# Will this change to a Trainium2 kernel pass its check?

The kernel runs 3 model parts in a row (mamba780, stable3, mt5d) on the 8 cores of one Trainium2 chip. It is written with Tile and Bass and kept as a source tree under src/, which a build step joins into one file. The check builds it, runs it in the instruction-level simulator with the race detector on, and compares the outputs with a reference. The source before the change passes.

## The change

~~~diff
--- a/src/common/exchange.py
+++ b/src/common/exchange.py
@@ -9,10 +9,8 @@
     def send(self, mine):
         cc = self.handle
         cc.remote_dma_broadcast_einops(self.every, mine, remote_sem=cc.sems[0], repeat="R p f -> S p R f")
-        trigger = cc.last_trigger
         cc.wait_inc(cc.sems[0], ARRIVALS, acquire=[self.every])
         self.block.__exit__(None, None, None)
-        return trigger
 def gather(k, every, mine):
-    return Gather(k, every).send(mine)
+    Gather(k, every).send(mine)
 
--- a/src/common/stream.py
+++ b/src/common/stream.py
@@ -4,8 +4,8 @@
     def __init__(self, k, lists):
         self.k, self.waiting = k, [load for loads in lists for load in loads]
         self.held = None
-    def hold(self, trigger):
-        self.held = trigger
+    def hold(self, arrived):
+        self.held = arrived
     def reach(self, stage):
         order, rows = self.k.arena.order, self.k.arena.rows
         later = []
@@ -14,7 +14,7 @@
                 piece = PIECE if name.startswith("s_") else None
                 load = self.k.nc.sync.dma_start(out=self.k[name][index], in_=source, max_dma_last_dim=piece)
                 if self.held is not None:
-                    follow(self.k, load, self.held, "bulk load after a send")
+                    follow(self.k, load, self.held, "bulk load after a gather")
                     self.held = None
             else:
                 later.append((name, index, source))
--- a/src/mamba780/norm.py
+++ b/src/mamba780/norm.py
@@ -4,7 +4,7 @@
 from src.mamba780.config import CC, CH, D, EPS, HEADS, KC, T, TAPS, UC
 def vectors(k):
     nc = k.nc
-    ps = k.bank(6, (P, 3 * HEADS), F32, "m_ps_vec")
+    ps = k.bank(3, (P, 3 * HEADS), F32, "m_ps_vec")
     pe.chain(k, ps[:], [(k["ones"][:1, :], k["m_small"][:])])
     nc.vector.tensor_copy(k["m_vec"][:], ps[:])
     for half in range(2):
--- a/src/mamba780/outproj.py
+++ b/src/mamba780/outproj.py
@@ -7,11 +7,12 @@
     return exchange.Gather(k, k["m_all"][:].bitcast(F32))
 def project(k, gather):
     nc, every = k.nc, k["m_all"]
-    k.stream.hold(gather.send(k["m_pack"][:].bitcast(F32)))
+    gather.send(k["m_pack"][:].bitcast(F32))
     nc.scalar.preload_act_table_set("natural_log_exp_and_others")
     pe.warm(k, 1, k["m_pack"][:, :CH], WARM)
     total = k["m_rms"][:]
-    nc.vector.tensor_reduce(out=total, in_=every[:].bitcast(F32)[:, :, CH // 2], axis=AX.X, op=ALU.add)
+    arrived = nc.vector.tensor_reduce(out=total, in_=every[:].bitcast(F32)[:, :, CH // 2], axis=AX.X, op=ALU.add)
+    k.stream.hold(arrived)
     inverse_root(k, total, total, 1.0 / INNER, EPS)
     ps = k.bank(0, (P, OUT), F32, "m_ps_out")
     pe.chain(k, ps[:], [(every[:, r, c * T : (c + 1) * T], k["m_wo"][:, r * CC + c, :]) for r in range(8) for c in range(CC)])
@@ -21,7 +22,6 @@
     for n, (a, b) in enumerate(PARTS):
         nc.vector.bn_stats(out=stat[:, 6 * n : 6 * n + 6], in_=out[:, a:b])
 def hand_over(k, every):
-    send = exchange.gather(k, every[:].bitcast(F32), k["m_out"][:].bitcast(F32))
-    k.stream.hold(send)
-    k.nc.sync.dma_start(out=k.outs[0][:, :].rearrange("p (r n) -> p r n", r=8), in_=every[:, :, :OUT])
+    exchange.gather(k, every[:].bitcast(F32), k["m_out"][:].bitcast(F32))
+    k.nc.gpsimd.dma_start(out=k.outs[0][:, :].rearrange("p (r n) -> p r n", r=8), in_=every[:, :, :OUT])
 
--- a/src/mamba780/plan.py
+++ b/src/mamba780/plan.py
@@ -3,10 +3,10 @@
 ROWS = [
     ("m_x", (P, D), BF16, "boot", "mamba_norm"),
     ("m_xs", (P, OUT), BF16, "boot", "mamba_out"),
-    ("m_small", (1, 3 * HEADS), BF16, "boot", "mamba_norm"),
+    ("m_small", (1, 3 * HEADS), BF16, "boot", "mamba_in"),
     ("m_ga", (P, KC), BF16, "boot", "mamba_norm"),
-    ("m_go", (CC, P), BF16, "boot", "mamba_norm"),
-    ("m_taps", (TAPS, UC * P), BF16, "boot", "mamba_norm"),
+    ("m_go", (CC, P), BF16, "boot", "mamba_in"),
+    ("m_taps", (TAPS, UC * P), BF16, "boot", "mamba_in"),
     ("m_wdt", (P, KC, HEADS), BF16, "boot", "mamba_in"),
     ("m_wu", (P, KC, UC * P), BF16, "boot", "mamba_in"),
     ("m_wz", (P, KC, CH), BF16, "boot", "mamba_in"),
@@ -17,9 +17,9 @@
     ("m_ht", (P, KC, T), BF16, "mamba_norm", "mamba_in"),
     ("m_vec", (P, 3 * HEADS), F32, "mamba_norm", "mamba_decay"),
     ("m_gcol", (P, CC), F32, "mamba_norm", "mamba_mix"),
-    ("m_tcol", (P, UC, TAPS), BF16, "mamba_norm", "mamba_norm"),
+    ("m_tcol", (P, UC, TAPS), BF16, "mamba_norm", "mamba_in"),
     ("m_diag", (P, UC, TAPS, P), BF16, "mamba_norm", "mamba_conv"),
-    ("m_scol", (P, CC), F32, "mamba_norm", "mamba_norm"),
+    ("m_scol", (P, CC), F32, "mamba_norm", "mamba_in"),
     ("m_sdiag", (P, CC, P), BF16, "mamba_norm", "mamba_mix"),
     ("m_ut", (P, UC, T + 4), BF16, "boot", "mamba_conv"),
     ("m_gate", (P, CC, T), F32, "mamba_in", "mamba_mix"),
--- a/src/schedule.py
+++ b/src/schedule.py
@@ -18,10 +18,10 @@
     pe.warm(k, 7, k["ones"][:], 36)
     gather = mamba_out.open_gather(k)
     k.enter("mamba_norm")
-    mamba_norm.vectors(k)
     mamba_norm.norm(k)
     k.enter("mamba_in")
     dt = inproj.steps(k)
+    mamba_norm.vectors(k)
     k.enter("mamba_decay")
     decay.step_sizes(k, dt)
     decay.fades(k)
@@ -39,8 +39,8 @@
     mamba_out.hand_over(k, k["s_y0"])
 def stable(k):
     stable_norm.vectors(k)
+    stable_norm.norm(k)
     k.enter("stable_norm")
-    stable_norm.norm(k)
     stable_norm.plain_row(k)
     k.enter("stable_qkv")
     qkv.residual(k)
--- a/src/stable3/config.py
+++ b/src/stable3/config.py
@@ -12,7 +12,7 @@
 EPS = 1e-6
 GROUP = 8
 OCTETS = 16
-FOLD = (1, 2)
+RUN = 10
 HALF = 64
 VALUES = OCTETS * GROUP * E + 64
 SHARDS = {
--- a/src/stable3/norm.py
+++ b/src/stable3/norm.py
@@ -19,7 +19,7 @@
     nc, stat, mean = k.nc, k["s_stat"], k["s_mean"]
     sent = k["s_y0"][:].bitcast(F32)[:, :, OUT // 2 :].rearrange("p r (n s) -> p r n s", n=2)
     parts = stat[:, :16].rearrange("p (r n) s -> p r n s", n=2)
-    nc.vector.tensor_copy(parts, sent)
+    k.stream.hold(nc.vector.tensor_copy(parts, sent))
     nc.vector.tensor_copy(stat[:, 16:], stat[:, :11])
     nc.vector.bn_aggr(out=mean[:, :2], in_=stat[:])
     inverse_root(k, mean[:, 2:3], mean[:, 1:2], 1.0, EPS)
--- a/src/stable3/outproj.py
+++ b/src/stable3/outproj.py
@@ -12,5 +12,5 @@
     exchange.gather(k, k["s_every"][:], k["s_out"][:])
 def store(k):
     every = k["s_every"]
-    k.nc.sync.dma_start(out=k.outs[1][:, :], in_=every[:].rearrange("p r n -> p (r n)"))
+    k.nc.gpsimd.dma_start(out=k.outs[1][:, :], in_=every[:].rearrange("p r n -> p (r n)"))
 
--- a/src/stable3/plan.py
+++ b/src/stable3/plan.py
@@ -1,6 +1,6 @@
 from src.common.base import BF16, F32, P, at
 from src.mamba780.config import SLOT
-from src.stable3.config import B, CH, D, E, FOLD, GROUP, HALF, HEADS, KC, OCTETS, S, TILES, TURN, VALUES, WIDE
+from src.stable3.config import B, CH, D, E, GROUP, HALF, HEADS, KC, OCTETS, S, TILES, TURN, VALUES, WIDE
 ROWS = [
     ("s_y0", (P, 8, SLOT), BF16, "mamba_hand", "stable_norm"),
     ("s_x2", (P, D), BF16, "stable_norm", "stable_qkv"),
@@ -8,16 +8,16 @@
     ("s_turn", (1, 2 * TURN), BF16, "boot", "stable_norm"),
     ("s_wq", (P, KC, CH), BF16, "boot", "stable_pairs"),
     ("s_wk", (P, KC, CH), BF16, "mamba_hand", "stable_t0"),
-    ("s_wv", (P, KC, CH), BF16, "mamba_hand", "stable_t0"),
+    ("s_wv", (P, KC, CH), BF16, "stable_norm", "stable_t0"),
     *((f"s_k{t}{a}", (P, HALF, E), BF16, "stable_norm", f"stable_t{t}") for t in range(TILES) for a in range(2)),
     *((f"s_v{t}", (P, VALUES), BF16, "stable_norm" if t < 2 else "stable_t1", f"stable_t{t}") for t in range(TILES)),
     ("s_wo", (E, 32, CH), BF16, "stable_t1", "stable_out"),
     ("s_gb", (P, 2, KC), F32, "mamba_norm", "stable_norm"),
     ("s_cs", (P, 2, 2 * TURN), F32, "mamba_norm", "stable_t0"),
-    ("s_stat", (P, 27, 6), F32, "stable_norm", "stable_norm"),
-    ("s_mean", (P, 4), F32, "stable_norm", "stable_norm"),
-    ("s_xn", (P, WIDE), BF16, "stable_norm", "stable_norm"),
-    ("s_ht", (P, KC, B), BF16, "stable_norm", "stable_t0"),
+    ("s_stat", (P, 27, 6), F32, "mamba_hand", "stable_norm"),
+    ("s_mean", (P, 4), F32, "mamba_hand", "stable_norm"),
+    ("s_xn", (P, WIDE), BF16, "mamba_hand", "stable_norm"),
+    ("s_ht", (P, KC, B), BF16, "mamba_hand", "stable_t0"),
     ("s_qkv", (B, 3, CH), BF16, "stable_pairs", "stable_t0"),
     ("s_res", (B, CH), BF16, "stable_qkv", "stable_out"),
     ("s_rot", (P, 2, TILES, 2 * TURN), F32, "stable_pairs", "stable_t0"),
@@ -26,7 +26,7 @@
     ("s_vn", (P, TILES, E), F32, "stable_t0", "stable_t2"),
     ("s_new", (P, TILES), F32, "stable_t0", "stable_t2"),
     *((f"s_prod{a}", (P, HALF, E), BF16, "stable_pairs", "stable_t2") for a in range(2)),
-    *((f"s_flat{a}", (P, E // FOLD[a], HALF), BF16, "stable_t0", "stable_t2") for a in range(2)),
+    ("s_s", (P, TILES, S), F32, "stable_t0", "stable_t2"),
     ("s_soft", (P, TILES, 8), F32, "stable_t0", "stable_t2"),
     ("s_p", (P, TILES, S), BF16, "stable_t0", "stable_t2"),
     *((f"s_{n}{a}", (P, GROUP, P), BF16, "stable_t0", "stable_t2") for n in ("pm", "pt") for a in range(2)),
--- a/src/stable3/qkv.py
+++ b/src/stable3/qkv.py
@@ -5,11 +5,11 @@
     pid = k.pid("sync")
     k.nc.sync.dma_start(out=k["s_res"][:], in_=k["s_x2"][FIRST : FIRST + B, ds(pid * CH, CH)])
 def project(k, n):
-    ps = k.bank(n, (B, CH), F32, "s_ps_qkv")
+    ps = k.bank(n + 1, (B, CH), F32, "s_ps_qkv")
     pe.chain(k, ps[:], [(k["s_ht"][:, c, :], k["s_w" + "qkv"[n]][:, c, :]) for c in range(KC)])
     k.nc.scalar.copy(k["s_qkv"][:, n, :], ps[:])
 def pairs(k, first, count):
-    ps = k.bank(3, (P, TILES, 512), F32, "s_ps_pair")
+    ps = k.bank(4, (P, TILES, 512), F32, "s_ps_pair")
     row = ps[:, :, : count * E].rearrange("p t (n e) -> p t n e", e=E)
     for t in range(TILES):
         pe.chain(k, row[:, t], [(k["pick"][:, t, h, :], k["s_qkv"][:, first : first + count, h * E : (h + 1) * E]) for h in range(HEADS)])
--- a/src/stable3/scores.py
+++ b/src/stable3/scores.py
@@ -1,23 +1,24 @@
 from src.common import pe
 from src.common.base import ALU, AX, F32, FN, P, spread
-from src.stable3.config import E, FOLD, HALF, S, SCALE
+from src.stable3.config import E, HALF, RUN, SCALE
 def scores(k, t):
     nc = k.nc
-    ps = k.bank(6, (P, S), F32, "s_ps_s")
     q = spread(k["s_q"][:, t, :], 1, HALF)
     for a in range(2):
-        prod, flat = k[f"s_prod{a}"], k[f"s_flat{a}"]
+        prod = k[f"s_prod{a}"]
         nc.vector.tensor_tensor(out=prod[:], in0=k[f"s_k{t}{a}"][:], in1=q, op=ALU.mult)
-        n = E
-        for _ in range(FOLD[a] - 1):
-            n //= 2
-            nc.vector.tensor_tensor(out=prod[:, :, :n], in0=prod[:, :, :n], in1=prod[:, :, n : 2 * n], op=ALU.add)
-        nc.scalar.copy(flat[:].rearrange("p e s -> p s e"), prod[:, :, :n])
-        pe.chain(k, ps[:, a * HALF : (a + 1) * HALF], [(k["ident"][:], flat[:, e, :]) for e in range(n)], first=a == 0)
-    return ps
+        ps = k.bank(2 * a, (P, 2, 512), F32, "s_ps_s")
+        part = HALF // 2
+        for g in range(2):
+            rows = prod[:, g * part : (g + 1) * part]
+            out = ps[:, g, : part * RUN].rearrange("p (s e) -> p s e", e=RUN)
+            pe.chain(k, out, [(k["ident"][:], rows[:, :, e : e + RUN]) for e in range(0, E, RUN)])
+        sums = k["s_s"][:, t, a * HALF : (a + 1) * HALF].rearrange("p (g s) -> p g s", g=2)
+        nc.vector.tensor_reduce(out=sums, in_=ps[:, :, : part * RUN].rearrange("p g (s e) -> p g s e", e=RUN), axis=AX.X, op=ALU.add)
+    return k["s_s"][:, t, :]
 def softmax(k, t, s):
     nc, soft = k.nc, k["s_soft"][:, t]
-    s, new = s[:], k["s_new"][:, t : t + 1]
+    new = k["s_new"][:, t : t + 1]
     top, shift, total, fresh = (soft[:, n : n + 1] for n in range(4))
     nc.vector.tensor_reduce(out=top, in_=s, axis=AX.X, op=ALU.max)
     nc.vector.tensor_scalar(out=shift, in0=top, scalar1=new, scalar2=-SCALE, op0=ALU.max, op1=ALU.mult)
--- a/src/stable3/values.py
+++ b/src/stable3/values.py
@@ -10,7 +10,7 @@
     out = pm[:].rearrange("m i (g p) -> m i g p", g=GROUP)
     nc.vector.tensor_scalar(out=k["s_p"][:, t, :], in0=k["s_p"][:, t, :], scalar1=inverse, scalar2=None, op0=ALU.mult)
     nc.vector.tensor_tensor(out=out, in0=spread(p, 2, GROUP), in1=mask, op=ALU.mult)
-    ps = k.bank(t % 2, (P, GROUP, P), BF16, "s_ps_pt")
+    ps = k.bank(4 + t % 2, (P, GROUP, P), BF16, "s_ps_pt")
     for i in range(GROUP):
         pe.flip(k, ps[:, i, :], pm[:, i, :])
     nc.scalar.copy(k[f"s_pt{t % 2}"][:], ps[:])
~~~

## Review

The diff moves vectors() in src/schedule.py behind inproj.steps, gives its PSUM tile bank 3, and shifts other bank numbers in qkv.py, scores.py and values.py. Which banks do the k.bank calls in src/ take, and where is bank defined?

~~~text
$ grep -rnE '\bbank\(|def (enter|bank|pid|reach|follow|chain|flip|warm)\b' src
src/stable3/norm.py:8:    g = k.bank(6, (P, 2 * KC), BF16, "s_ps_g")
src/stable3/norm.py:11:    ps = k.bank(6, (P, 2 * TURN), F32, "s_ps_turn")
src/stable3/norm.py:34:        ps = k.bank(bank, (P, b - a, P), BF16, "s_ps_ht")
src/stable3/values.py:13:    ps = k.bank(t % 2, (P, GROUP, P), BF16, "s_ps_pt")
src/stable3/outproj.py:8:    ps = k.bank(0, (B, CH), F32, "s_ps_out")
src/stable3/scores.py:6:    ps = k.bank(6, (P, S), F32, "s_ps_s")
src/stable3/qkv.py:8:    ps = k.bank(n, (B, CH), F32, "s_ps_qkv")
src/stable3/qkv.py:12:    ps = k.bank(3, (P, TILES, 512), F32, "s_ps_pair")
src/mamba780/mix.py:5:    ps = k.bank(7, (P, T), F32, "m_ps_link")
src/mamba780/mix.py:9:    ps = k.bank(3, (P, CC, P), BF16, "m_ps_val")
src/mamba780/mix.py:17:    ps = k.bank(6, (P, CC, T), F32, "m_ps_mix")
src/mamba780/mix.py:25:    ss = k.bank(7, (P, 1), F32, "m_ps_ss")
src/mamba780/norm.py:7:    ps = k.bank(6, (P, 3 * HEADS), F32, "m_ps_vec")
src/mamba780/norm.py:13:    col = k.bank(7, (P, 2, 512), BF16, "m_ps_col")
src/mamba780/norm.py:29:        ps = k.bank(4 + half, (P, KC // 2, T), BF16, "m_ps_ht")
src/mamba780/inproj.py:5:    ps = k.bank(6, (P, HEADS), F32, "m_ps_dt")
src/mamba780/inproj.py:14:    ps = k.bank(0, (P, UC, T), F32, "m_ps_u")
src/mamba780/inproj.py:19:    ps = k.bank(2, (P, CC, T), F32, "m_ps_z")
src/mamba780/decay.py:16:    run = k.bank(6, (P, HEADS), F32, "m_ps_run")
src/mamba780/decay.py:19:    ps = k.bank(4, (P, HEADS, T), F32, "m_ps_fade")
src/mamba780/conv.py:5:    ps = k.bank(0, (P, UC, T), F32, "m_ps_conv")
src/mamba780/outproj.py:16:    ps = k.bank(0, (P, OUT), F32, "m_ps_out")
src/schedule.py:49:    mix = k.bank(7, (P, HEADS * B), F32, "s_ps_mix")
src/common/arena.py:46:    def bank(self, first, shape, dtype, name):
src/common/stream.py:9:    def reach(self, stage):
src/common/order.py:2:def follow(k, later, earlier, reason):
src/common/pe.py:2:def chain(k, out, pairs, first=True, last=True):
src/common/pe.py:6:def warm(k, bank, view, n):
src/common/pe.py:7:    ps = k.bank(bank, (P, view.shape[-1]), F32, "warm")
src/common/pe.py:10:def flip(k, out, in_):
src/common/kernel.py:5:    def enter(self, stage):
src/common/kernel.py:9:    def bank(self, *args):
src/common/kernel.py:10:        return self.arena.bank(*args)
src/common/kernel.py:13:    def pid(self, engine):
src/mt5d/selfattn.py:14:    v = k.bank(2, (T, CH), F32, "t_ps_v")
src/mt5d/selfattn.py:17:    s = k.bank(3, (T, HEADS, T), F32, "t_ps_s")
src/mt5d/selfattn.py:21:    pt = k.bank(4, (T, HEADS, T), BF16, "t_ps_pt")
src/mt5d/selfattn.py:22:    mix = k.bank(5, (P, 2, T), F32, "t_ps_mix")
src/mt5d/norm.py:10:    ps = k.bank(7, (P, KC, T), BF16, "t_ps_ht")
src/mt5d/cross.py:11:    mix = k.bank(5, (P, 2, T), F32, "t_ps_cmix")
(49 lines in all)
~~~

The list shows bank in src/common/arena.py line 46 and the k.bank calls among the 40 lines printed: m_ps_dt takes bank 6, the old bank of m_ps_vec, and m_ps_z takes bank 2. How does the arena place rows by stage and how does bank release an earlier holder of the same PSUM bank, which decides whether the later vectors() can close a cycle?

~~~text
$ cat -n src/common/arena.py | sed -n '1,70p'
1	from src.common.base import P, WORD
2	SBUF_BYTES = 212_800
3	ALIGN = 64
4	BANK = 2048
5	BANKS = 8
6	def width(shape, dtype):
7	    n = WORD[dtype]
8	    for s in shape[1:]:
9	        n *= s
10	    return n
11	class Arena:
12	    def __init__(self, tc, stages, rows):
13	        self.tc, self.order = tc, {s: i for i, s in enumerate(stages)}
14	        self.rows = {r[0]: r for r in rows}
15	        assert len(self.rows) == len(rows), "a tile name is used twice"
16	        self.offset = self._place(rows)
17	        self.tiles, self.counts = {}, {}
18	    def _life(self, row):
19	        a, b = self.order[row[3]], self.order[row[4]]
20	        assert a <= b, row
21	        return a, b
22	    def _place(self, rows):
23	        offset, placed = {}, []
24	        for row in sorted(rows, key=lambda r: (-width(r[1], r[2]), self._life(r)[0])):
25	            size = -(-width(row[1], row[2]) // ALIGN) * ALIGN
26	            a, b = self._life(row)
27	            taken = sorted((o, o + s) for o, s, c, d in placed if a <= d and c <= b)
28	            at = 0
29	            for lo, hi in taken:
30	                if at + size <= lo:
31	                    break
32	                at = max(at, hi)
33	            assert at + size <= SBUF_BYTES, f"no room for {row[0]}: {at + size} bytes"
34	            offset[row[0]] = at
35	            placed.append((at, size, a, b))
36	        self.used = max(o + s for o, s, _, _ in placed)
37	        return offset
38	    def open(self, stack):
39	        self.sbuf = stack.enter_context(self.tc.sbuf_pool(name="arena", bufs=1))
40	        self.psum = stack.enter_context(self.tc.psum_pool(name="banks", bufs=1))
41	    def __getitem__(self, name):
42	        if name not in self.tiles:
43	            _, shape, dtype, _, _ = self.rows[name]
44	            self.tiles[name] = self.sbuf.tile(list(shape), dtype, name=name, offset=self.offset[name])
45	        return self.tiles[name]
46	    def bank(self, first, shape, dtype, name):
47	        n = self.counts[name] = self.counts.get(name, 0) + 1
48	        assert first * BANK + width(shape, dtype) <= BANKS * BANK and shape[0] <= P
49	        return self.psum.tile(list(shape), dtype, name=f"{name}_{n}", offset=first * BANK)
~~~

The arena lets two rows share bytes only if their stage ranges are disjoint, opens tiles at first access, and bank only gives an offset, so release is left to Tile's pool. In src/schedule.py, which stage is entered around each moved call, vectors() and stable_norm.norm(), and what runs next to it?

~~~text
$ cat -n src/schedule.py | sed -n '1,80p'
1	from src.common import pe
2	from src.common.base import F32, P
3	from src.mamba780 import conv, decay, inproj
4	from src.mamba780 import mix as mamba_mix
5	from src.mamba780 import norm as mamba_norm
6	from src.mamba780 import outproj as mamba_out
7	from src.mt5d import cross, ffn, memory, selfattn
8	from src.stable3 import norm as stable_norm
9	from src.stable3 import outproj as stable_out
10	from src.stable3 import qkv, scores, values
11	from src.stable3.config import B, HEADS, TILES
12	STAGES = [
13	    "boot", "mamba_norm", "mamba_in", "mamba_decay", "mamba_conv", "mamba_mix", "mamba_out", "mamba_hand",
14	    "stable_norm", "stable_qkv", "stable_pairs", "stable_t0", "stable_t1", "stable_t2", "stable_out",
15	    "mt5_self", "mt5_cross", "mt5_ffn", "end",
16	]
17	def mamba(k):
18	    pe.warm(k, 7, k["ones"][:], 36)
19	    gather = mamba_out.open_gather(k)
20	    k.enter("mamba_norm")
21	    mamba_norm.vectors(k)
22	    mamba_norm.norm(k)
23	    k.enter("mamba_in")
24	    dt = inproj.steps(k)
25	    k.enter("mamba_decay")
26	    decay.step_sizes(k, dt)
27	    decay.fades(k)
28	    inproj.channels(k)
29	    inproj.gate(k)
30	    k.enter("mamba_conv")
31	    conv.conv(k)
32	    k.enter("mamba_mix")
33	    mamba_mix.links(k)
34	    mamba_mix.values(k)
35	    mamba_mix.mix(k)
36	    k.enter("mamba_out")
37	    mamba_out.project(k, gather)
38	    k.enter("mamba_hand")
39	    mamba_out.hand_over(k, k["s_y0"])
40	def stable(k):
41	    stable_norm.vectors(k)
42	    k.enter("stable_norm")
43	    stable_norm.norm(k)
44	    stable_norm.plain_row(k)
45	    k.enter("stable_qkv")
46	    qkv.residual(k)
47	    k.enter("stable_pairs")
48	    qkv.query(k)
49	    mix = k.bank(7, (P, HEADS * B), F32, "s_ps_mix")
50	    for t in range(TILES):
51	        k.enter(f"stable_t{t}")
52	        values.clear_pads(k, t)
53	        s = scores.scores(k, t)
54	        if t == 0:
55	            qkv.key_and_value(k)
56	        scores.softmax(k, t, s)
57	        values.weights(k, t)
58	        values.mix(k, t, mix)
59	    values.finish(k, mix)
60	    k.enter("stable_out")
61	    stable_out.send(k)
62	    memory.transpose(k)
63	    stable_out.project(k)
64	    stable_out.hand_over(k)
65	    memory.keys(k)
66	    stable_out.store(k)
67	def mt5(k):
68	    k.enter("mt5_self")
69	    selfattn.run(k, memory.values)
70	    k.enter("mt5_cross")
71	    cross.run(k)
72	    k.enter("mt5_ffn")
73	    ffn.run(k)
~~~

The schedule shows vectors() moving from before norm() to after inproj.steps, whose result dt stays live until decay.step_sizes. From the schedule's imports, does src/mamba780/norm.py make norm() depend on anything vectors() writes, and which rows does vectors() read after mamba_in is entered?

~~~text
$ cat -n src/mamba780/norm.py | sed -n '1,45p'
1	from src.common import pe
2	from src.common.base import ALU, BF16, F32, FN, P, spread
3	from src.common.norms import rms_scale
4	from src.mamba780.config import CC, CH, D, EPS, HEADS, KC, T, TAPS, UC
5	def vectors(k):
6	    nc = k.nc
7	    ps = k.bank(6, (P, 3 * HEADS), F32, "m_ps_vec")
8	    pe.chain(k, ps[:], [(k["ones"][:1, :], k["m_small"][:])])
9	    nc.vector.tensor_copy(k["m_vec"][:], ps[:])
10	    for half in range(2):
11	        rows = slice(64 * half, 64 * half + 64)
12	        nc.vector.tensor_copy(k["m_scol"][rows, :], k["m_vec"][rows, 2 * HEADS + half :: 2])
13	    col = k.bank(7, (P, 2, 512), BF16, "m_ps_col")
14	    for m in range(UC):
15	        pe.flip(k, col[:, 0, TAPS * m : TAPS * m + TAPS], k["m_taps"][:, m * P : (m + 1) * P])
16	    pe.flip(k, col[:, 1, :CC], k["m_go"][:])
17	    nc.vector.tensor_copy(k["m_tcol"][:], col[:, 0, : UC * TAPS].rearrange("p (m j) -> p m j", j=TAPS))
18	    nc.vector.tensor_copy(k["m_gcol"][:], col[:, 1, :CC])
19	    for m in range(UC):
20	        nc.gpsimd.tensor_tensor(out=k["m_diag"][:, m], in0=spread(k["ident"][:], 1, TAPS), in1=spread(k["m_tcol"][:, m], 2, P), op=ALU.mult)
21	    nc.gpsimd.tensor_tensor(out=k["m_sdiag"][:], in0=spread(k["ident"][:], 1, CC), in1=spread(k["m_scol"][:], 2, P), op=ALU.mult)
22	    nc.gpsimd.memset(k["m_ut"][:, :, :3], 0.0)
23	def norm(k):
24	    nc = k.nc
25	    rms_scale(k, k["m_scale"][:], k["m_x"][:], k["m_junk"][:], EPS)
26	    nc.vector.tensor_scalar(out=k["m_xn"][:], in0=k["m_x"][:], scalar1=k["m_scale"][:], scalar2=None, op0=ALU.mult)
27	    xn = k["m_xn"][:].rearrange("t (p c) -> t c p", c=KC)
28	    for half in range(2):
29	        ps = k.bank(4 + half, (P, KC // 2, T), BF16, "m_ps_ht")
30	        a = half * KC // 2
31	        for c in range(KC // 2):
32	            pe.flip(k, ps[:, c, :], xn[:, a + c, :])
33	        g = k["m_ga"][:, a : a + KC // 2]
34	        nc.vector.tensor_tensor(out=k["m_ht"][:, a : a + KC // 2, :], in0=ps[:], in1=spread(g, 2, T), op=ALU.mult)
~~~

From the arena's use of stage ranges and from the s_ rows in the diff, what are the stage ranges and sizes of the rows in src/stable3/plan.py, and what are the constants that fix them?

~~~text
$ grep -rnE '^ +\*?\(+f?"[ms]_|^[A-Z]+(, [A-Z]+)* = ' src
src/stable3/config.py:2:B, D = 96, 2560
src/stable3/config.py:3:FIRST = 32
src/stable3/config.py:4:WIDE = 1536
src/stable3/config.py:5:KC = D // 128
src/stable3/config.py:6:WC = WIDE // 128
src/stable3/config.py:7:HEADS, E, S = 4, 80, 128
src/stable3/config.py:8:CH = HEADS * E
src/stable3/config.py:9:TILES = 3
src/stable3/config.py:10:TURN = 10
src/stable3/config.py:11:SCALE = 0.111803399
src/stable3/config.py:12:EPS = 1e-6
src/stable3/config.py:13:GROUP = 8
src/stable3/config.py:14:OCTETS = 16
src/stable3/config.py:15:FOLD = (1, 2)
src/stable3/config.py:16:HALF = 64
src/stable3/config.py:17:VALUES = OCTETS * GROUP * E + 64
src/stable3/config.py:18:SHARDS = {
src/stable3/plan.py:4:ROWS = [
src/stable3/plan.py:5:    ("s_y0", (P, 8, SLOT), BF16, "mamba_hand", "stable_norm"),
src/stable3/plan.py:6:    ("s_x2", (P, D), BF16, "stable_norm", "stable_qkv"),
src/stable3/plan.py:7:    ("s_g", (2 * KC, P), BF16, "boot", "stable_norm"),
src/stable3/plan.py:8:    ("s_turn", (1, 2 * TURN), BF16, "boot", "stable_norm"),
src/stable3/plan.py:9:    ("s_wq", (P, KC, CH), BF16, "boot", "stable_pairs"),
src/stable3/plan.py:10:    ("s_wk", (P, KC, CH), BF16, "mamba_hand", "stable_t0"),
src/stable3/plan.py:11:    ("s_wv", (P, KC, CH), BF16, "mamba_hand", "stable_t0"),
src/stable3/plan.py:12:    *((f"s_k{t}{a}", (P, HALF, E), BF16, "stable_norm", f"stable_t{t}") for t in range(TILES) for a in range(2)),
src/stable3/plan.py:13:    *((f"s_v{t}", (P, VALUES), BF16, "stable_norm" if t < 2 else "stable_t1", f"stable_t{t}") for t in range(TILES)),
src/stable3/plan.py:14:    ("s_wo", (E, 32, CH), BF16, "stable_t1", "stable_out"),
src/stable3/plan.py:15:    ("s_gb", (P, 2, KC), F32, "mamba_norm", "stable_norm"),
src/stable3/plan.py:16:    ("s_cs", (P, 2, 2 * TURN), F32, "mamba_norm", "stable_t0"),
src/stable3/plan.py:17:    ("s_stat", (P, 27, 6), F32, "stable_norm", "stable_norm"),
src/stable3/plan.py:18:    ("s_mean", (P, 4), F32, "stable_norm", "stable_norm"),
src/stable3/plan.py:19:    ("s_xn", (P, WIDE), BF16, "stable_norm", "stable_norm"),
src/stable3/plan.py:20:    ("s_ht", (P, KC, B), BF16, "stable_norm", "stable_t0"),
src/stable3/plan.py:21:    ("s_qkv", (B, 3, CH), BF16, "stable_pairs", "stable_t0"),
src/stable3/plan.py:22:    ("s_res", (B, CH), BF16, "stable_qkv", "stable_out"),
src/stable3/plan.py:23:    ("s_rot", (P, 2, TILES, 2 * TURN), F32, "stable_pairs", "stable_t0"),
src/stable3/plan.py:24:    ("s_q", (P, TILES, E), BF16, "stable_pairs", "stable_t2"),
src/stable3/plan.py:25:    ("s_kn", (P, TILES, E), F32, "stable_t0", "stable_t0"),
src/stable3/plan.py:26:    ("s_vn", (P, TILES, E), F32, "stable_t0", "stable_t2"),
(135 lines in all)
~~~

In norm.py, norm() reads m_x, m_xn and m_ga and nothing from vectors(), so that order is free; vectors() reads m_small, m_taps and m_go in mamba_in. The constants list stopped at 40 of 135 lines and left the mamba rows unshown. In src/mamba780/inproj.py, does steps(), which now precedes vectors(), read m_vec, and what stays in its bank 6?

~~~text
$ cat -n src/mamba780/inproj.py | sed -n '1,40p'
1	from src.common import pe
2	from src.common.base import F32, FN, P
3	from src.mamba780.config import CC, HEADS, KC, T, UC
4	def steps(k):
5	    ps = k.bank(6, (P, HEADS), F32, "m_ps_dt")
6	    pe.chain(k, ps[:], [(k["m_ht"][:, c, :], k["m_wdt"][:, c, :]) for c in range(KC)])
7	    return ps
8	def project(k, ps, weight, chunks):
9	    for c in range(KC):
10	        for m in range(chunks):
11	            opens = c == 0 and m % 4 == 0
12	            k.nc.tensor.matmul(ps[:, m, :], weight[:, c, m * P : (m + 1) * P], k["m_ht"][:, c, :], start=opens, stop=c == KC - 1, skip_group_check=True)
13	def channels(k):
14	    ps = k.bank(0, (P, UC, T), F32, "m_ps_u")
15	    project(k, ps, k["m_wu"], UC)
16	    k.nc.scalar.copy(k["m_ut"][:, :2, 3 : 3 + T], ps[:, :2, :])
17	    k.nc.vector.tensor_copy(k["m_ut"][:, 2:, 3 : 3 + T], ps[:, 2:, :])
18	def gate(k):
19	    ps = k.bank(2, (P, CC, T), F32, "m_ps_z")
20	    project(k, ps, k["m_wz"], CC)
21	    k.nc.scalar.activation(out=k["m_gate"][:], in_=ps[:], func=FN.Silu)
~~~

steps() reads m_ht and m_wdt and returns its bank 6 tile, so it does not read m_vec; vectors() in bank 3 stays clear of that live bank. The exchange hunk drops the trigger that the bulk loads followed. In src/common/exchange.py, on which handle and semaphores does a Gather open, send and wait?

~~~text
$ cat -n src/common/exchange.py | sed -n '1,30p'
1	from src.common.base import CORES
2	GROUP = [list(range(CORES))]
3	ARRIVALS = 16
4	class Gather:
5	    def __init__(self, k, every):
6	        self.every = every
7	        self.block = k.tc.collective(replica_groups=GROUP, shared_outs=[every], sems=1)
8	        self.handle = self.block.__enter__()
9	    def send(self, mine):
10	        cc = self.handle
11	        cc.remote_dma_broadcast_einops(self.every, mine, remote_sem=cc.sems[0], repeat="R p f -> S p R f")
12	        trigger = cc.last_trigger
13	        cc.wait_inc(cc.sems[0], ARRIVALS, acquire=[self.every])
14	        self.block.__exit__(None, None, None)
15	        return trigger
16	def gather(k, every, mine):
17	    return Gather(k, every).send(mine)
~~~

Gather.send broadcasts with one semaphore and waits for 16 arrivals with acquire on the shared tile, so reads of it stay behind that wait; the engine was not shown. The hunks change hold, the stage entry and the names FOLD and s_flat. Where in src/ are hold, follow, gather, FOLD, s_s and gpsimd used?

~~~text
$ grep -rnE 'hold\(|follow\(|held|gather\(|Gather\(|FOLD|s_flat|gpsimd|\"s_s\"|\.sync\.' src
src/stable3/norm.py:46:    nc.gpsimd.tensor_copy(x[:, :WIDE].rearrange("p (r n) -> p r n", n=OUT), k["s_y0"][:, :, :OUT])
src/stable3/norm.py:47:    nc.gpsimd.tensor_copy(x[:, WIDE:], x[:, : D - WIDE])
src/stable3/config.py:15:FOLD = (1, 2)
src/stable3/values.py:28:        k.nc.gpsimd.memset(k["s_vs"][:, :, E:], 0.0)
src/stable3/values.py:29:    k.nc.gpsimd.memset(k[f"s_v{t}"][:, OCTETS * GROUP * E :], 0.0)
src/stable3/plan.py:3:from src.stable3.config import B, CH, D, E, FOLD, GROUP, HALF, HEADS, KC, OCTETS, S, TILES, TURN, VALUES, WIDE
src/stable3/plan.py:29:    *((f"s_flat{a}", (P, E // FOLD[a], HALF), BF16, "stable_t0", "stable_t2") for a in range(2)),
src/stable3/outproj.py:5:    exchange.gather(k, k["s_all"][:], k["s_mix"][:].rearrange("e h b -> e (h b)"))
src/stable3/outproj.py:12:    exchange.gather(k, k["s_every"][:], k["s_out"][:])
src/stable3/outproj.py:15:    k.nc.sync.dma_start(out=k.outs[1][:, :], in_=every[:].rearrange("p r n -> p (r n)"))
src/stable3/scores.py:3:from src.stable3.config import E, FOLD, HALF, S, SCALE
src/stable3/scores.py:9:        prod, flat = k[f"s_prod{a}"], k[f"s_flat{a}"]
src/stable3/scores.py:12:        for _ in range(FOLD[a] - 1):
src/stable3/qkv.py:6:    k.nc.sync.dma_start(out=k["s_res"][:], in_=k["s_x2"][FIRST : FIRST + B, ds(pid * CH, CH)])
src/mamba780/norm.py:20:        nc.gpsimd.tensor_tensor(out=k["m_diag"][:, m], in0=spread(k["ident"][:], 1, TAPS), in1=spread(k["m_tcol"][:, m], 2, P), op=ALU.mult)
src/mamba780/norm.py:21:    nc.gpsimd.tensor_tensor(out=k["m_sdiag"][:], in0=spread(k["ident"][:], 1, CC), in1=spread(k["m_scol"][:], 2, P), op=ALU.mult)
src/mamba780/norm.py:22:    nc.gpsimd.memset(k["m_ut"][:, :, :3], 0.0)
src/mamba780/outproj.py:6:def open_gather(k):
src/mamba780/outproj.py:7:    return exchange.Gather(k, k["m_all"][:].bitcast(F32))
src/mamba780/outproj.py:10:    k.stream.hold(gather.send(k["m_pack"][:].bitcast(F32)))
src/mamba780/outproj.py:24:    send = exchange.gather(k, every[:].bitcast(F32), k["m_out"][:].bitcast(F32))
src/mamba780/outproj.py:25:    k.stream.hold(send)
src/mamba780/outproj.py:26:    k.nc.sync.dma_start(out=k.outs[0][:, :].rearrange("p (r n) -> p r n", r=8), in_=every[:, :, :OUT])
src/schedule.py:19:    gather = mamba_out.open_gather(k)
src/common/stream.py:6:        self.held = None
src/common/stream.py:7:    def hold(self, trigger):
src/common/stream.py:8:        self.held = trigger
src/common/stream.py:15:                load = self.k.nc.sync.dma_start(out=self.k[name][index], in_=source, max_dma_last_dim=piece)
src/common/stream.py:16:                if self.held is not None:
src/common/stream.py:17:                    follow(self.k, load, self.held, "bulk load after a send")
src/common/stream.py:18:                    self.held = None
src/common/order.py:2:def follow(k, later, earlier, reason):
src/common/consts.py:14:    k.nc.gpsimd.memset(out, keep)
src/common/consts.py:15:    k.nc.gpsimd.affine_select(out=out, in_=out, pattern=pattern, base=base, channel_multiplier=step, compare_op=compare, fill=fill)
src/common/consts.py:18:    k.nc.gpsimd.memset(k["ones"][:], 1.0)
src/common/consts.py:20:        k.nc.gpsimd.memset(k["eps"][:, n : n + 1], value)
src/common/exchange.py:16:def gather(k, every, mine):
src/common/exchange.py:17:    return Gather(k, every).send(mine)
src/mt5d/memory.py:6:    k.nc.gpsimd.memset(k["t_mix"][:], 0.0)
src/mt5d/attention.py:23:    exchange.gather(k, every[:], mix[:].rearrange("p s t -> p (s t)"))
(42 lines in all)
~~~

That grep listed hold's callers and follow in src/common/order.py, and FOLD and s_flat only inside files that the diff rewrites, with two lines unshown; gpsimd also serves src/stable3/norm.py 46 to 47. In src/stable3/norm.py, which rows and PSUM banks do vectors(), norm() and plain_row() touch, now that norm() runs before stable_norm is entered?

~~~text
$ cat -n src/stable3/norm.py | sed -n '1,50p'
1	from src.common import pe
2	from src.common.base import ALU, BF16, F32, FN, P
3	from src.common.norms import inverse_root
4	from src.mamba780.config import OUT
5	from src.stable3.config import B, D, EPS, FIRST, KC, TURN, WC, WIDE
6	def vectors(k):
7	    nc = k.nc
8	    g = k.bank(6, (P, 2 * KC), BF16, "s_ps_g")
9	    pe.flip(k, g[:], k["s_g"][:])
10	    nc.vector.tensor_copy(k["s_gb"][:].rearrange("p a c -> p (a c)"), g[:])
11	    ps = k.bank(6, (P, 2 * TURN), F32, "s_ps_turn")
12	    pe.chain(k, ps[:], [(k["ones"][:1, :], k["s_turn"][:])])
13	    cs = k["s_cs"]
14	    for half in range(2):
15	        out = slice(half * TURN, (half + 1) * TURN)
16	        nc.vector.tensor_copy(cs[:, 0, out], ps[:, :TURN])
17	        nc.vector.tensor_scalar(out=cs[:, 1, out], in0=ps[:, TURN:], scalar1=2.0 * half - 1.0, scalar2=None, op0=ALU.mult)
18	def statistics(k):
19	    nc, stat, mean = k.nc, k["s_stat"], k["s_mean"]
20	    sent = k["s_y0"][:].bitcast(F32)[:, :, OUT // 2 :].rearrange("p r (n s) -> p r n s", n=2)
21	    parts = stat[:, :16].rearrange("p (r n) s -> p r n s", n=2)
22	    nc.vector.tensor_copy(parts, sent)
23	    nc.vector.tensor_copy(stat[:, 16:], stat[:, :11])
24	    nc.vector.bn_aggr(out=mean[:, :2], in_=stat[:])
25	    inverse_root(k, mean[:, 2:3], mean[:, 1:2], 1.0, EPS)
26	def norm(k):
27	    nc, y0 = k.nc, k["s_y0"][:, :, :OUT]
28	    statistics(k)
29	    mean = k["s_mean"]
30	    xn = k["s_xn"][:].rearrange("p (r n) -> p r n", n=OUT)
31	    for a, b in ((0, 4), (4, 8)):
32	        nc.vector.tensor_scalar(out=xn[:, a:b], in0=y0[:, a:b], scalar1=mean[:, :1], scalar2=mean[:, 2:3], op0=ALU.subtract, op1=ALU.mult)
33	    for bank, a, b in ((3, 0, 6), (4, 6, 12)):
34	        ps = k.bank(bank, (P, b - a, P), BF16, "s_ps_ht")
35	        for c in range(a, b):
36	            pe.flip(k, ps[:, c - a, :], k["s_xn"][:, c * P : (c + 1) * P])
37	        for c in [*range(a, b), *range(WC + a, min(WC + b, KC))]:
38	            gain, bias = k["s_gb"][:, 0, c : c + 1], k["s_gb"][:, 1, c : c + 1]
39	            out, in_ = k["s_ht"][:, c, :], ps[:, c % WC - a, FIRST : FIRST + B]
40	            if bank == 4:
41	                nc.scalar.activation(out=out, in_=in_, func=FN.Identity, scale=gain, bias=bias)
42	            else:
43	                nc.vector.tensor_scalar(out=out, in0=in_, scalar1=gain, scalar2=bias, op0=ALU.mult, op1=ALU.add)
44	def plain_row(k):
45	    nc, x = k.nc, k["s_x2"]
46	    nc.gpsimd.tensor_copy(x[:, :WIDE].rearrange("p (r n) -> p r n", n=OUT), k["s_y0"][:, :, :OUT])
47	    nc.gpsimd.tensor_copy(x[:, WIDE:], x[:, : D - WIDE])
~~~

norm() touches s_y0, s_gb and the four rows that the diff lets start at mamba_hand, plus banks 3 and 4; s_x2 belongs to plain_row() after the entry. Open hazards: the held load's new cross-engine wait, the output DMAs on gpsimd, SBUF room, scores banks. In src/common, what does follow add, and which rows does an entry load?

~~~text
$ grep -rnE 'follow|dep|stage|later|reason|earlier|stream|def pid|engine|order\[|PIECE' src/common
src/common/arena.py:12:    def __init__(self, tc, stages, rows):
src/common/arena.py:13:        self.tc, self.order = tc, {s: i for i, s in enumerate(stages)}
src/common/arena.py:19:        a, b = self.order[row[3]], self.order[row[4]]
src/common/stream.py:1:from src.common.order import follow
src/common/stream.py:2:PIECE = 1280
src/common/stream.py:9:    def reach(self, stage):
src/common/stream.py:11:        later = []
src/common/stream.py:13:            if order[rows[name][3]] <= order[stage]:
src/common/stream.py:14:                piece = PIECE if name.startswith("s_") else None
src/common/stream.py:17:                    follow(self.k, load, self.held, "bulk load after a send")
src/common/stream.py:20:                later.append((name, index, source))
src/common/stream.py:21:        self.waiting = later
src/common/order.py:2:def follow(k, later, earlier, reason):
src/common/order.py:4:    k.tc.add_manual_dep(later.ins, earlier.ins.name, info, reason=reason)
src/common/kernel.py:4:        self.index, self.stream = {}, None
src/common/kernel.py:5:    def enter(self, stage):
src/common/kernel.py:6:        self.stream.reach(stage)
src/common/kernel.py:13:    def pid(self, engine):
src/common/kernel.py:14:        if engine not in self.index:
src/common/kernel.py:15:            self.index[engine] = getattr(self.nc, engine).partition_id()
src/common/kernel.py:16:        return self.index[engine]
~~~

follow adds a manual dependency on an instruction's name, and an entry issues every load whose start stage is reached on sync, so both held instructions precede the loads that wait. The kind of edge in order.py line 3 stayed unshown. The two output stores move to gpsimd: what do the library files say of gpsimd DMAs beside a collective's broadcast, its trigger engine or its queue?

~~~text
$ grep -rnE 'last_trigger|def wait_inc|def remote_dma_broadcast|trigger_dma|swdge.*(ring|queue|outstanding|prep|assert)|prepare_only|pending.*(gpsimd|Pool)|gpsimd.*(queue|ring|pending|prepared)' lib/concourse
(library or docs, not printed)
~~~

The grep pointed to lib/concourse/tile.py 952 to 1008, where the broadcast sets last_trigger, to line 638 on its edges, and to a check of SWDGE ring order. In tile.py from 952, are the send's preparation and trigger on gpsimd?

~~~text
$ cat -n lib/concourse/tile.py | sed -n '950,1022p'
(library or docs, not printed)
~~~

The tile.py lines show the broadcast issued on gpsimd as a hostgen trigger, which is kept in last_trigger; they do not show whether another gpsimd DMA may come in between. SBUF placement, order.py line 3, decay.py and the rest of softmax stay unread.

## Verdict

1. The change runs vectors() after inproj.steps, stable_norm.norm() before its stage entry, holds loads for vector reads, moves two stores to gpsimd and finishes the score sums from PSUM with a tensor_reduce into s_s.
2. steps() returns its bank 6 tile (inproj.py 5-7), passed to step_sizes (schedule.py 26). Bank 6 for vectors() would have met that tile; bank 3 and m_ps_col's bank 7 (norm.py 13) do not. steps() reads no m_vec, norm() reads nothing from vectors(), and the late reads of m_small, m_taps, m_go, m_tcol and m_scol have ranges extended to mamba_in. Closed.
3. stable_norm.norm() uses s_stat, s_mean, s_xn and s_ht, which the plan now starts at mamba_hand. Closed for the ranges.
4. Scores use banks 0 to 3: 32 positions times RUN 10 is 320 of 512 columns, each group of 32 in its own bank, and E 80 divides by 10. Pairs use 4 to 6, mix 7. Closed for the layout; the pool's waits were not read.
5. Each held instruction is emitted before the entry whose load follows it, so emission shows no cycle. The edge's kind is unread: open.
6. The gpsimd stores follow wait_inc in emission; the broadcast is also on gpsimd. Their queue interplay is open, likely safe.
7. SBUF placement after the range changes is open: channels() reads m_ht after mamba_decay is entered. It weighs most, but likely holds.

Forecast: passes.

## The check

~~~text
tile_stack_mamba780_stable3_mt5d.py: 34 modules, 998 lines
Relative error of output 0 in the simulator: 3.954e-03
Relative error of output 1 in the simulator: 5.103e-03
Relative error of output 2 in the simulator: 7.989e-03
1 passed
~~~

## What the pass rests on

The check passed with relative errors of 3.954e-03, 5.103e-03 and 7.989e-03, so the order holds, without showing why. The bank of m_ps_vec is the likely pivot, as dt stays live in bank 6 past vectors(). Which line of src/mamba780/decay.py first reads dt, and does that step also need m_vec, written by vectors()?

~~~text
$ grep -rnE 'def |dt|m_vec|bank' src/mamba780/decay.py
4:def step_sizes(k, ps):
6:    z, a, dt = s[:, 0], s[:, 1], s[:, 2]
7:    nc.vector.tensor_tensor(out=z, in0=ps[:], in1=k["m_vec"][:, :HEADS], op=ALU.add)
11:    nc.vector.scalar_tensor_tensor(out=dt, in0=z, scalar=0.0, in1=a, op0=ALU.max, op1=ALU.add)
12:    nc.scalar.activation(out=s[:, 3], in_=k["m_vec"][:, HEADS : 2 * HEADS], func=FN.Exp)
13:    nc.vector.scalar_tensor_tensor(out=k["m_dta"][:], in0=dt, scalar=-1.0, in1=s[:, 3], op0=ALU.mult, op1=ALU.mult)
14:def fades(k):
16:    run = k.bank(6, (P, HEADS), F32, "m_ps_run")
17:    pe.chain(k, run[:], [(k["upto"][:], k["m_dta"][:])])
19:    ps = k.bank(4, (P, HEADS, T), F32, "m_ps_fade")
21:        row = k["m_dta"][:, h : h + 1].broadcast_to([P, P])
~~~

decay.py line 7 is the read: it adds dt's bank 6 tile to m_vec, so dt must live until vectors() has filled m_vec through m_ps_vec. Whether a bank shared by both would cycle or be overwritten rests on Tile's release rule. Where does lib/concourse/tile.py say when a tile with a fixed offset is released to a later overlapping one?

~~~text
$ grep -rnE '[Oo]verlap|[Rr]elease|tile slot|offset=' lib/concourse/tile.py
(library or docs, not printed)
~~~

The lines found in tile.py do not state the rule for overlapping offsets. It may be written in the documentation pages. Where does docs/ say what happens when a new tile overlaps an older one whose last reader comes later in the program?

~~~text
$ grep -rnE 'tile slot|overlapping|deadlock|last (use|access|read)|offset=' docs
(library or docs, not printed)
~~~

The grep pointed to docs/trainium-docs/programming-models/02-tile.md lines 48 to 66, which say that tiles with offsets may overlap and which give a wait for such tiles. Does the page say what the newer tile's first write waits for?

~~~text
$ cat -n docs/trainium-docs/programming-models/02-tile.md | sed -n '46,68p'
(library or docs, not printed)
~~~

Line 48 of 02-tile.md gives the wait for tiles placed with an offset: a tile's first write waits for the last use of tiles written earlier on its bytes. Here the read at decay.py line 7 depends on m_ps_vec. Does returning m_ps_vec to bank 6, with nothing else altered, stop the build?

Bank 3 for m_ps_vec keeps vectors() off bank 6, where inproj.steps leaves dt until decay.py line 7 adds it to m_vec. In bank 6 the first write of m_ps_vec must wait for that last use of m_ps_dt, while the use waits for m_vec, which norm.py line 9 copies from m_ps_vec. These waits form a cycle, so Tile's scheduler should refuse the kernel at the build, before any core runs.

~~~diff
--- a/src/mamba780/norm.py
+++ b/src/mamba780/norm.py
@@ -4,7 +4,7 @@
 from src.mamba780.config import CC, CH, D, EPS, HEADS, KC, T, TAPS, UC
 def vectors(k):
     nc = k.nc
-    ps = k.bank(3, (P, 3 * HEADS), F32, "m_ps_vec")
+    ps = k.bank(6, (P, 3 * HEADS), F32, "m_ps_vec")
     pe.chain(k, ps[:], [(k["ones"][:1, :], k["m_small"][:])])
     nc.vector.tensor_copy(k["m_vec"][:], ps[:])
     for half in range(2):
~~~

Deadlock at the build is likely: Tile's scheduler should report a wait for a tile slot, with the write of m_ps_vec_1 waiting for m_ps_dt_1 to be released, and no core should run.

~~~text
tile_stack_mamba780_stable3_mt5d.py: 34 modules, 998 lines
E   concourse.bass_interp.DeadlockException: Deadlock detected!
E   Tile m_ps_vec_1_246 (needed by I-247, InstMatmult from src/common/pe.py:5) is waiting for a slot of tag 'offset=12288 bytes=2048 bufs=1 align_bytes=32' of pool 'banks' (bufs=1); all of that tag's slots are held by m_ps_dt_1_233.
E   Tile t_mix_1347 (needed by I-1348, InstMemset from src/mt5d/memory.py:6) is waiting for a slot of tag 'offset=119296 bytes=384 bufs=1 align_bytes=32' of pool 'arena' (bufs=1); live tiles on the bytes of that tag's free slots: s_k11_602.
E   Tile t_wq_1131 (needed by I-1132, InstDMACopy from src/common/stream.py:15) is waiting for a slot of tag 'offset=106752 bytes=2304 bufs=1 align_bytes=32' of pool 'arena' (bufs=1); live tiles on the bytes of that tag's free slots: s_k10_600.
E   Tile t_wk_1133 (needed by I-1134, InstDMACopy from src/common/stream.py:15) is waiting for a slot of tag 'offset=109056 bytes=2304 bufs=1 align_bytes=32' of pool 'arena' (bufs=1); live tiles on the bytes of that tag's free slots: s_k10_600, s_k11_602.
E   Tile t_wv_1135 (needed by I-1136, InstDMACopy from src/common/stream.py:15) is waiting for a slot of tag 'offset=111360 bytes=2304 bufs=1 align_bytes=32' of pool 'arena' (bufs=1); live tiles on the bytes of that tag's free slots: s_k11_602.
E   Tile t_wcq_1137 (needed by I-1138, InstDMACopy from src/common/stream.py:15) is waiting for a slot of tag 'offset=113664 bytes=2304 bufs=1 align_bytes=32' of pool 'arena' (bufs=1); live tiles on the bytes of that tag's free slots: s_k11_602.
E   Tile t_wg_1334 (needed by I-1335, InstDMACopy from src/common/stream.py:15) is waiting for a slot of tag 'offset=100608 bytes=3072 bufs=1 align_bytes=32' of pool 'arena' (bufs=1); live tiles on the bytes of that tag's free slots: s_k10_600.
E   Tile t_wu_1336 (needed by I-1337, InstDMACopy from src/common/stream.py:15) is waiting for a slot of tag 'offset=103680 bytes=3072 bufs=1 align_bytes=32' of pool 'arena' (bufs=1); live tiles on the bytes of that tag's free slots: s_k10_600.
E   If the tiles on a line above must be live at the same time, raise bufs= for their tag or give some of them another tag.
E   If tiles on the same bytes must be live at the same time, give one of them other bytes, for example with offset= or a larger ring window.
Core 0 deadlocked waiting for tile slot m_ps_vec_1_246 (space=PSUM, bytes=262144, tag=Some("offset=12288 bytes=2048 bufs=1 align_bytes=32_banks_98")) in I-247
Core 0 deadlocked waiting for tile slot t_mix_1347 (space=SB, bytes=49152, tag=Some("offset=119296 bytes=384 bufs=1 align_bytes=32_arena_95")) in I-1348
Core 0 deadlocked waiting for tile slot t_wq_1131 (space=SB, bytes=294912, tag=Some("offset=106752 bytes=2304 bufs=1 align_bytes=32_arena_95")) in I-1132
Core 0 deadlocked waiting for tile slot t_wk_1133 (space=SB, bytes=294912, tag=Some("offset=109056 bytes=2304 bufs=1 align_bytes=32_arena_95")) in I-1134
Core 0 deadlocked waiting for tile slot t_wv_1135 (space=SB, bytes=294912, tag=Some("offset=111360 bytes=2304 bufs=1 align_bytes=32_arena_95")) in I-1136
Core 0 deadlocked waiting for tile slot t_wcq_1137 (space=SB, bytes=294912, tag=Some("offset=113664 bytes=2304 bufs=1 align_bytes=32_arena_95")) in I-1138
Core 0 deadlocked waiting for tile slot t_wg_1334 (space=SB, bytes=393216, tag=Some("offset=100608 bytes=3072 bufs=1 align_bytes=32_arena_95")) in I-1335
Core 0 deadlocked waiting for tile slot t_wu_1336 (space=SB, bytes=393216, tag=Some("offset=103680 bytes=3072 bufs=1 align_bytes=32_arena_95")) in I-1337
(cores stuck: [0]; every core's waits and its program are in check.log)
1 failed
~~~

## Why

In the changed src/schedule.py, vectors() comes after inproj.steps, whose tile m_ps_dt in PSUM bank 6 is still to be read at src/mamba780/decay.py line 7. That line adds it to m_vec, which src/mamba780/norm.py line 9 copies from m_ps_vec, so that read cannot precede the write of m_ps_vec. Bank 3 keeps m_ps_vec off those bytes, and the check passed. With bank 6 put back and nothing else altered, Tile's scheduler stopped the build: m_ps_vec_1 waited for a slot held by m_ps_dt_1. The runs do not isolate the held loads, the gpsimd stores, the SBUF ranges or the score banks. Bank 6 held for m_ps_vec while vectors() preceded steps(), and bank 3 held after it; bank 6 failed once m_ps_dt came first and its later read needed m_vec.

Read before the verdict: src/common/arena.py:1-70, src/schedule.py:1-80, src/mamba780/norm.py:1-45, src/mamba780/inproj.py:1-40, src/common/exchange.py:1-30, src/stable3/norm.py:1-50, lib/concourse/tile.py:950-1022.
